# Will this change to a Trainium2 kernel pass its check?

The kernel runs 3 model parts in a row (siglip, confl, internlm) on the 8 cores of one Trainium2 chip. It is written with Tile and Bass and kept as a source tree under src/, which a build step joins into one file. The check builds it, runs it in the instruction-level simulator with the race detector on, and compares the outputs with a reference. The source before the change passes.

## The change

~~~diff
--- a/src/common/attention.py
+++ b/src/common/attention.py
@@ -8,7 +8,6 @@
 def score(nc, a, s, n, i, q, k):
     if n + i > 1:
         nc.tensor.wait_ge(s.at_e, n + i - 1)
-        warm(nc, a, 1, i % 2)
     nc.tensor.matmul(a.f32(i % 2), q(i % 2, i // 2), k(i % 2), start=True, stop=True).then_inc(s.at_s, 1)
 def peak(nc, a, s, n, i):
     nc.vector.wait_ge(s.at_s, n + i + 1)
@@ -20,18 +19,20 @@
         nc.scalar.wait_ge(s.at_t, n + i - 2)
     nc.scalar.activation(a["P"][:, i % 3, :], a.f32(i % 2), ACT.Exp, bias=sm[:, 0:1], accum_out=sm[:, 1:2]).then_inc(s.at_e, 1)
 def scale(nc, a, s, n, i):
-    v, sm, P = nc.vector, a["sm"][:, i % 4, :], a["P"][:, i % 3, :]
+    v, sm = nc.vector, a["sm"][:, i % 4, :]
     v.wait_ge(s.at_e, n + i + 1)
     v.reciprocal(sm[:, 2:3], sm[:, 1:2])
     v.drain()
-    v.tensor_scalar(P, P, sm[:, 2:3], None, ALU.mult).then_inc(s.at_p, 1)
+    if n + i > 2:
+        v.wait_ge(s.at_t, n + i - 2)
+    v.tensor_scalar(a["inverse"][:, i % 3, :], a["ident"][:, :], sm[:, 2:3], None, ALU.mult).then_inc(s.at_p, 1)
 def turn(nc, a, s, n, i):
     t, P, ps = nc.tensor, a["P"][:, i % 3, :], a.f32(5 + i % 2)
     t.wait_ge(s.at_p, n + i + 1)
     if n + i > 1:
         t.wait_ge(s.at_c, n + i - 1)
     for c in range(4):
-        x = t.matmul(ps[:, c * 128 : c * 128 + 128], P[:, c * 128 : c * 128 + 128], a["ident"][:, :], start=True, stop=True, skip_group_check=True)
+        x = t.matmul(ps[:, c * 128 : c * 128 + 128], P[:, c * 128 : c * 128 + 128], a["inverse"][:, i % 3, :], start=True, stop=True, skip_group_check=True)
     x.then_inc(s.at_t, 1)
 def keep(nc, a, s, n, i):
     nc.scalar.wait_ge(s.at_t, n + i + 1)
--- a/src/common/plan.py
+++ b/src/common/plan.py
@@ -32,6 +32,7 @@
     yield chain(67776, 86272, ("hI", [128, 8, 128], BF), ("it1", [128, 384], F), ("it2", [128, 384], F), ("rot", [128, 384], F), ("vN", [128, 128], BF),
                 ("snew", [128, 2], F), ("qb", [128, 256], BF), ("qI", [128, 128, 2], BF), ("sT", [128, 256], F), ("im", [128, 4], F), ("isum", [128, 8], F),
                 ("iP", [128, 2, 128], F), ("iPb", [128, 2, 128], BF), ("idiag", [128, 2, 128], BF), ("iPT", [128, 128, 2], BF), ("mixI", [128, 256], BF))
+    yield chain(68288, 70336, ("inverse", [128, 3, 128], BF))
     yield chain(77536, 86272, ("rowL", [4, 10, 256], BF))
     yield chain(94880, 128480, ("sw_qkv", [128, 3, 9, 144], BF), ("sw_o", [72, 2, 1152], BF), ("sw_up", [128, 9, 538], BF), ("sw_down", [128, 5, 1152], BF))
     yield chain(94464, 102656, ("v0", [128, 32, 128], BF))
--- a/src/internlm/keys.py
+++ b/src/internlm/keys.py
@@ -2,7 +2,7 @@
 GROUP = 8
 def chunk(nc, a, s, stream, c, banks):
     t = nc.tensor
-    t.wait_ge(*stream.at(plan.KEYS + c + c // 4))
+    t.wait_ge(*stream.at(plan.KEYS + c))
     for i in range(2):
         ps, n = a.b16(banks[i]), 2 * c + i
         if n > 1:
--- a/src/internlm/plan.py
+++ b/src/internlm/plan.py
@@ -1,7 +1,7 @@
-KEYS = 42
-W = KEYS + 9
+KEYS = 43
+W = KEYS + 8
 WO, ICOS, ISIN = range(W + 6, W + 9)
-VALS = (KEYS + 4, W + 11, W + 9, W + 10)
+VALS = (KEYS - 1, W + 11, W + 9, W + 10)
 KB, VB = 16, 32
 def vectors(vec, ins):
     for t in range(2):
@@ -9,7 +9,7 @@
 def keys(nc, a, stream, ins, chunks):
     src = ins["internlm_k_past"].rearrange("b k s e -> s (b k) e")
     for c in chunks:
-        stream.load(nc.sync, KEYS + c + c // 4, a["kTc"][:, KB * c : KB * c + KB, :], src[:, KB * c : KB * c + KB, :])
+        stream.load(nc.sync, KEYS + c, a["kTc"][:, KB * c : KB * c + KB, :], src[:, KB * c : KB * c + KB, :])
 def values(nc, a, stream, ins, c):
     src = ins["internlm_v_past"].rearrange("b k s e -> s (b k) e")
     stream.load(nc.sync, VALS[c], a[f"v{c}"][:, :, :], src[:, VB * c : VB * c + VB, :])
--- a/src/schedule.py
+++ b/src/schedule.py
@@ -23,6 +23,7 @@
     vectors.load(nc.scalar, vs, a["rowS"], s.vec_in)
     splan.load(nc, a, stream, ins)
     consts.make(nc, a, s)
+    nc.sync.wait_ge(*stream.at(splan.WV))
     splan.load_rest(nc, a, stream, ins)
     pid = nc.sync.partition_id()
     cplan.load(nc, a, stream, ins, pid)
@@ -30,7 +31,6 @@
     iplan.vectors(vc, ins)
     vectors.load(nc.sync, vt, a["rowT"], s.vec_in3)
     vectors.load_columns(nc.sync, vc, a["colC"], s.vec_in2)
-    iplan.keys(nc, a, stream, ins, range(4))
     nc.tensor.wait_ge(s.con_dve, 1)
     ps, loaded = a.f32(7, vs.w), (s.vec_in, 16 * len(vs.loads))
     vectors.columns(nc, a, vs, a["rowS"], ps, loaded, s.vec_pe, slice(0, 18))
@@ -44,10 +44,10 @@
     nc.sync.wait_ge(s.v_pe, 4)
     iplan.values(nc, a, stream, ins, 0)
     nc.sync.wait_ge(s.vec_pe, 3)
-    for h in range(2):
-        nc.sync.wait_ge(s.gat[h], 16)
-        nc.sync.wait_ge(s.up_pe, 5 * h + 1)
-        iplan.keys(nc, a, stream, ins, range(4 + 2 * h, 6 + 2 * h))
+    for r in range(4):
+        nc.sync.wait_ge(s.gat[r % 2], 16 * (r // 2 + 1))
+        nc.sync.wait_ge(s.up_pe, (1, 6, 11, 15)[r])
+        iplan.keys(nc, a, stream, ins, range(2 * r, 2 * r + 2))
     nc.sync.wait_ge(s.gat[1], 48)
     iplan.weights(nc, a, stream, ins)
     iplan.last(nc, a, stream, ins)
~~~

## Review

The change touches attention, the memory plan, key loads, stream indices and the order of the schedule. How does src/schedule.py order the loads and the compute before the change?

~~~text
$ cat -n src/schedule.py | sed -n '1,80p'
1	from concourse import mybir
2	from src.common import consts, outputs, own, plan, vectors
3	from src.common.arena import Arena
4	from src.common.sems import Sems
5	from src.common.stream import Stream
6	from src.common.warm import table, warm
7	from src.confl import attn, chain, conv, ff, tables
8	from src.confl import plan as cplan
9	from src.confl import qkv as cqkv
10	from src.internlm import keys, mix, scores, spread
11	from src.internlm import plan as iplan
12	from src.internlm import qkv as iqkv
13	from src.siglip import entry
14	from src.siglip import layer as siglip
15	from src.siglip import plan as splan
16	ACT = mybir.ActivationFunctionType
17	BF = mybir.dt.bfloat16
18	TAIL = "junk hI it1 it2 rot vN snew qb qI sT im isum iP iPb idiag iPT hall1 ident ident32 ics iw_qkv kTc xown recv0 sel selg brow st mv tot nw tmp0 normO gsum y1_0 y1_1"
19	LAST = "vN idiag iPT v0 v1 v2 v3 mixI iw_o part0 recv0 perm y1_1 sel y2 y2all"
20	LATER = "y2 y2all mixI y1_0 hI it1 it2 rot vN snew qb qI sT im isum iP iPb idiag iPT".split()
21	def prologue(nc, a, s, stream, ins, vs, vc, vt):
22	    splan.vectors(vs, ins)
23	    vectors.load(nc.scalar, vs, a["rowS"], s.vec_in)
24	    splan.load(nc, a, stream, ins)
25	    consts.make(nc, a, s)
26	    splan.load_rest(nc, a, stream, ins)
27	    pid = nc.sync.partition_id()
28	    cplan.load(nc, a, stream, ins, pid)
29	    cplan.vectors(vc, vt, ins, pid)
30	    iplan.vectors(vc, ins)
31	    vectors.load(nc.sync, vt, a["rowT"], s.vec_in3)
32	    vectors.load_columns(nc.sync, vc, a["colC"], s.vec_in2)
33	    iplan.keys(nc, a, stream, ins, range(4))
34	    nc.tensor.wait_ge(s.con_dve, 1)
35	    ps, loaded = a.f32(7, vs.w), (s.vec_in, 16 * len(vs.loads))
36	    vectors.columns(nc, a, vs, a["rowS"], ps, loaded, s.vec_pe, slice(0, 18))
37	    nc.scalar.wait_ge(s.vec_pe, 1)
38	    nc.scalar.copy(a["biasA"][:, :], ps[:, 0:9])
39	    nc.scalar.copy(a["gainA"][:, :], ps[:, 9:18]).then_inc(s.col_act, 1)
40	    entry.residual_load(nc, a, s, ins, nc.gpsimd.partition_id())
41	    nc.tensor.wait_ge(s.col_act, 1)
42	    vectors.columns(nc, a, vs, a["rowS"], ps, loaded, s.vec_pe, slice(18, None))
43	def later_loads(nc, a, s, stream, ins):
44	    nc.sync.wait_ge(s.v_pe, 4)
45	    iplan.values(nc, a, stream, ins, 0)
46	    nc.sync.wait_ge(s.vec_pe, 3)
47	    for h in range(2):
48	        nc.sync.wait_ge(s.gat[h], 16)
49	        nc.sync.wait_ge(s.up_pe, 5 * h + 1)
50	        iplan.keys(nc, a, stream, ins, range(4 + 2 * h, 6 + 2 * h))
51	    nc.sync.wait_ge(s.gat[1], 48)
52	    iplan.weights(nc, a, stream, ins)
53	    iplan.last(nc, a, stream, ins)
54	    iplan.values(nc, a, stream, ins, 2)
55	    iplan.values(nc, a, stream, ins, 3)
56	    nc.sync.wait_ge(s.dn_pe, 40)
57	    nc.sync.wait_ge(s.conv, 16)
58	    iplan.values(nc, a, stream, ins, 1)
59	def blocks(nc, a, s, stream, vs, vc, vt, full):
60	    S, C = (lambda n: a["vecS"][:, vs.col[n] :]), (lambda n: a["vecC"][:, vc.col[n] :])
61	    C1 = lambda n: C(n)[:, 0:1]
62	    key = lambda c: keys.chunk(nc, a, s, stream, c, (4, 7))
63	    got = lambda h, k, row, factor: chain.collect(nc, a, s, h, k, cplan.ROW[row][1], factor, stream.at(cplan.ROW[row][0]))
64	    take = lambda h: chain.handover(nc, a, s, h, 1, 288, stream.at(splan.BD))
65	    go = lambda h, k, n: chain.settle(nc, a, s, h, k, n)
66	    out = lambda h, k: own.launch(nc, a, s, h, k, 256)
67	    def finish():
68	        vectors.keep(nc, a.f32(7, vs.w), a["vecS"][:, 0 : vs.w], (s.vec_pe, 2), s.vec_dve)
69	        for eng in (nc.scalar, nc.vector, nc.tensor):
70	            eng.wait_ge(s.vec_dve, 1)
71	    siglip.start(nc, a, s, stream, S("b_q"), finish)
72	    siglip.mixes(nc, a, s, stream)
73	    table(nc, a, ACT.Gelu_apprx_tanh, 0)
74	    siglip.collect(nc, a, s, stream, 0)
75	    siglip.settle(nc, a, s, 0)
76	    own.launch(nc, a, s, 0, 0, 288)
77	    nc.tensor.wait_ge(s.at_x, 4)
78	    tables.norms(nc, a, s, stream)
79	    nc.vector.wait_ge(s.tab_act, 7)
80	    nc.tensor.wait_ge(s.tab_act, 7)
~~~

The answer: the prologue issues four key chunks on sync at line 33 and later_loads issues the rest behind gat and up_pe waits. In what order does blocks run the key chunks?

~~~text
$ cat -n src/schedule.py | sed -n '80,159p'
80	    nc.tensor.wait_ge(s.tab_act, 7)
81	    siglip.collect(nc, a, s, stream, 1)
82	    up_bias = a["vecS"][:, vs.col["b_up"] : vs.col["b_up"] + 4], S("b_up_t")
83	    siglip.up(nc, a, s, stream, 0, up_bias, {0: lambda: siglip.settle(nc, a, s, 1), 1: lambda: own.launch(nc, a, s, 1, 0, 288)})
84	    vectors.columns(nc, a, vt, a["rowT"], a.f32(4, 15), (s.vec_in3, 16), s.vec_pe)
85	    vectors.keep(nc, a.f32(4, 15), a["taps"][:, :], (s.vec_pe, 3), s.vec_dve)
86	    vectors.keep(nc, a["colC"][:, 0 : vc.w], a["vecC"][:, 0 : vc.w], (s.vec_in2, 16 * len(vc.loads)), s.vec_dve)
87	    for eng in (nc.scalar, nc.vector):
88	        eng.wait_ge(s.vec_dve, 3)
89	    tables.expand(nc, a, s, stream, a["taps"])
90	    siglip.down(nc, a, s, stream, 0, {})
91	    siglip.up(nc, a, s, stream, 1, up_bias, {2: lambda: take(0), 4: lambda: go(0, 1, 0)})
92	    siglip.down(nc, a, s, stream, 1, {1: lambda: out(0, 1)})
93	    table(nc, a, ACT.Silu, 1)
94	    tables.turn(nc, a, s)
95	    up1 = lambda h, hooks: ff.up(nc, a, s, stream, h, "f1", 10 + 4 * h, 2, C("b_f1up"), cplan.F1UP, hooks)
96	    down1 = lambda h, hooks: ff.down(nc, a, s, stream, h, "f1", 10 + 4 * h, (24 + 4 * h, 18 + 4 * h, 6), cplan.F1DOWN, hooks)
97	    up1(0, {2: lambda: take(1), 3: lambda: go(1, 1, 0)})
98	    down1(0, {0: lambda: out(1, 1)})
99	    nc.tensor.wait_ge(s.tab_dve, 3)
100	    key(0)
101	    up1(1, {1: lambda: got(0, 2, "b_f1down", 0.5), 2: lambda: go(0, 2, 1), 3: lambda: own.launch(nc, a, s, 0, 2, 256, False)})
102	    down1(1, {})
103	    cqkv.project(nc, a, s, stream, 0, 3, (26, 6), C1, {1: lambda: got(1, 2, "b_f1down", 0.5), 2: lambda: go(1, 2, 1)})
104	    out(1, 2)
105	    cqkv.rotate(nc, a, s, 0)
106	    cqkv.project(nc, a, s, stream, 1, 3, (26, 6), C1)
107	    table(nc, a, ACT.Exp, 2)
108	    cqkv.rotate(nc, a, s, 1)
109	    for h in range(2):
110	        outputs.send(nc, s, full[0], a[f"y0_{h}"][:, :], h, s.yout0)
111	    attn.run(nc, a, s, stream, 8, 4, (32, 26, 6))
112	    table(nc, a, ACT.Sigmoid, 3)
113	    for h in range(2):
114	        got(h, 3, "b_o", 1.0)
115	        go(h, 3, 2)
116	        out(h, 3)
117	    key(1)
118	    nc.tensor.wait_ge(s.dn_act, 30)
119	    nc.tensor.wait_ge(s.dn_dve, 10)
120	    conv.glu(nc, a, s, stream, 0, 4, C1)
121	    key(2)
122	    conv.glu(nc, a, s, stream, 1, 4, C1)
123	    table(nc, a, ACT.Silu, 4)
124	    nc.tensor.wait_ge(s.kt_act, 6)
125	    iqkv.fold(nc, a, s, stream, C("ilm_g0"), 0)
126	    conv.taps(nc, a, s)
127	    iqkv.fold(nc, a, s, stream, C("ilm_g1"), 1)
128	    for c in (3, 4):
129	        keys.chunk(nc, a, s, stream, c, (2, 3))
130	    conv.norm(nc, a, s, C1)
131	    nc.tensor.wait_ge(s.kt_act, 10)
132	    for j, h in enumerate((1, 0)):
133	        conv.project(nc, a, s, stream, h, (40 + 4 * j, 30 + 2 * j, 10 + 2 * j), {})
134	    nc.tensor.wait_ge(s.cv_dve, 4)
135	    for h in (1, 0):
136	        got(h, 4, "b_pw2", 1.0)
137	        go(h, 4, 3)
138	        out(h, 4)
139	        key(6 - h)
140	    up2 = lambda j, h, hooks: ff.up(nc, a, s, stream, h, "f2", 18 + 4 * j, 5, C("b_f2up"), cplan.F2UP, hooks)
141	    down2 = lambda j, h, hooks, later=None: ff.down(nc, a, s, stream, h, "f2", 18 + 4 * j, (48 + 4 * j, 34 + 4 * j, 14), cplan.F2DOWN, hooks, later)
142	    up2(0, 1, {})
143	    down2(0, 1, {})
144	    up2(1, 0, {3: lambda: got(1, 5, "b_f2down", 0.5)})
145	    def last_norm():
146	        own.average(nc, a, s, 1, 5)
147	        chain.final(nc, a, s, 1, 5)
148	        spread.square(nc, a, s)
149	    def last_spread():
150	        spread.average(nc, a, s, 11)
151	        spread.normalize(nc, a, s)
152	    rest = []
153	    down2(1, 0, {0: last_norm, 2: last_spread}, rest)
154	    spread.launch(nc, a, s)
155	    nc.gpsimd.wait_ge(s.gat[1], 96)
156	    for send in rest:
157	        send()
158	    key(7)
159	def tail(nc, a, s, stream, full):
~~~

The change also gives a new tensor called inverse a place at 68288. Which tensors lie at 68288 to 70336 and how does the plan place them?

~~~text
$ cat -n src/common/plan.py | sed -n '1,80p'
1	from concourse import mybir
2	BF, F = mybir.dt.bfloat16, mybir.dt.float32
3	SLAB = 208896
4	def chain(o, end, *items):
5	    out = {}
6	    for name, shape, dtype in items:
7	        n = 4 if dtype == F else 2
8	        for s in shape[1:]:
9	            n *= s
10	        out[name] = (o, shape, dtype)
11	        o += -(-n // 32) * 32
12	    assert o <= end, (items[0][0], o, end)
13	    return out
14	def tables():
15	    yield chain(0, 2176, ("ident", [128, 128], BF), ("sel", [128, 2, 32], BF), ("gsum", [128, 128], F), ("selg", [4, 128], BF), ("perm", [128, 128], BF),
16	                ("fold", [128, 32], F), ("ident32", [128, 128], F), ("junk", [128, 8], F))
17	    yield chain(2176, 11072, ("biasA", [128, 9], BF), ("gainA", [128, 9], F), ("colC", [128, 96], BF), ("vecS", [128, 64], F), ("vecC", [128, 96], F), ("taps", [128, 15], F),
18	                ("brow", [4, 8, 288], BF), ("qkvb", [128, 6], F))
19	    yield chain(11072, 22528, ("xown", [128, 2, 288], F), ("xn0", [128, 288], BF), ("xn1", [128, 288], BF), ("tmp0", [128, 288], F), ("tmp1", [128, 288], F),
20	                ("normO", [128, 2, 256], BF), ("hsend0", [128, 288], BF), ("hsend1", [128, 288], BF), ("st", [128, 2, 6], F),
21	                ("mv", [128, 2, 2], F), ("tot", [128, 2, 4], F), ("nw", [128, 2, 2, 4], F), ("y0_0", [128, 288], BF), ("y0_1", [128, 288], BF), ("y1_0", [128, 256], BF), ("y1_1", [128, 256], BF), ("y2", [128, 256], BF))
22	    yield chain(22528, 55296, ("hall0", [128, 8, 288], BF), ("hall1", [128, 8, 288], BF), ("part0", [128, 2, 1152], BF), ("part1", [128, 2, 1152], BF),
23	                ("recv0", [128, 2, 1152], BF), ("recv1", [128, 2, 1152], BF), ("hid0", [128, 5, 256], BF), ("hid1", [128, 5, 256], BF))
24	    yield chain(22528, 50176, ("h1", [128, 9, 512], BF), ("xnat", [128, 4, 1152], BF), ("xn1_0", [128, 1152], BF), ("xn1_1", [128, 1152], BF),
25	                ("st1", [128, 4, 3, 6], F), ("mv1", [128, 4, 2], F), ("nx1", [128, 2, 2], F), ("nw1", [128, 2, 2, 2], F), ("x64", [64, 1152], BF))
26	    yield chain(50176, 55296, ("y2all", [128, 8, 256], BF))
27	    yield chain(55296, 67776, ("qT", [128, 2, 512], BF), ("kT", [128, 2, 512], BF), ("V", [128, 4, 144], BF), ("P", [128, 3, 512], BF),
28	                ("PT", [128, 2, 512], BF), ("mixT", [128, 2, 512], BF), ("sm", [128, 4, 4], F))
29	    yield chain(67776, 86272, ("cs", [128, 2, 4, 32], BF), ("cexp", [128, 8, 128], BF), ("cosT", [128, 512], BF), ("sinT", [128, 512], BF), ("swap", [128, 128], BF),
30	                ("diag", [128, 15, 128], BF), ("uT", [128, 526], BF), ("qraw", [128, 512], BF), ("kraw", [128, 512], BF), ("vraw", [128, 2, 256], BF), ("rt", [128, 2, 256], F),
31	                ("sig", [128, 2, 256], F), ("cst", [128, 4, 6], F), ("cmv", [128, 4, 2], F), ("csq", [128, 2, 4], F), ("ctot", [128, 2, 4], F), ("cstall", [128, 8, 8], F), ("cn", [128, 4, 128], BF))
32	    yield chain(67776, 86272, ("hI", [128, 8, 128], BF), ("it1", [128, 384], F), ("it2", [128, 384], F), ("rot", [128, 384], F), ("vN", [128, 128], BF),
33	                ("snew", [128, 2], F), ("qb", [128, 256], BF), ("qI", [128, 128, 2], BF), ("sT", [128, 256], F), ("im", [128, 4], F), ("isum", [128, 8], F),
34	                ("iP", [128, 2, 128], F), ("iPb", [128, 2, 128], BF), ("idiag", [128, 2, 128], BF), ("iPT", [128, 128, 2], BF), ("mixI", [128, 256], BF))
35	    yield chain(77536, 86272, ("rowL", [4, 10, 256], BF))
36	    yield chain(94880, 128480, ("sw_qkv", [128, 3, 9, 144], BF), ("sw_o", [72, 2, 1152], BF), ("sw_up", [128, 9, 538], BF), ("sw_down", [128, 5, 1152], BF))
37	    yield chain(94464, 102656, ("v0", [128, 32, 128], BF))
38	    yield chain(144864, 153056, ("v1", [128, 32, 128], BF))
39	    yield chain(102656, 110848, ("iw_o", [128, 2, 2048], BF))
40	    yield chain(112096, 128480, ("v2", [128, 32, 128], BF), ("v3", [128, 32, 128], BF))
41	    yield chain(128480, 175584, ("cw_f1up", [128, 8, 512], BF), ("cw_f1down", [128, 4, 1024], BF), ("cw_qkv", [128, 3, 8, 128], BF), ("cw_o", [128, 1, 1024], BF),
42	                ("cw_pw1", [128, 2, 8, 128], BF), ("cw_pw2", [128, 1, 1024], BF), ("cw_f2up", [128, 8, 512], BF), ("cw_f2down", [128, 4, 1024], BF))
43	    yield chain(128480, 144864, ("iw_qkv", [128, 16, 512], BF))
44	    yield chain(175584, SLAB, ("kTc", [128, 128, 128], BF), ("ics", [128, 2, 64], BF))
45	    yield chain(55296, 67776, ("rowS", [1, 5632], BF))
46	    yield chain(191968, 208352, ("rowT", [1, 1920], BF), ("sg_qkv", [128, 3, 9, 144], BF))
47	    yield chain(86272, 94464, ("normS", [128, 2, 288], BF), ("normL", [128, 8, 256], BF))
~~~

The stream indices move in this change. How does Stream.load map an index to a queue and a semaphore, and what does at return?

~~~text
$ cat -n src/common/stream.py | sed -n '1,60p'
1	RING = 16
2	class Stream:
3	    def __init__(self, tc):
4	        self.ring = [tc.alloc_semaphore(f"load{i}") for i in range(RING)]
5	    def at(self, i):
6	        return self.ring[i % RING], 16 * (i // RING + 1)
7	    def load(self, eng, i, out, in_):
8	        if i >= RING:
9	            eng.wait_ge(self.ring[i % RING], 16 * (i // RING))
10	        eng.dma_start(out=out, in_=in_).then_inc(self.ring[i % RING], 16)
~~~

The change places inverse at 68288 to 69056 (3 times 128 times 2 bytes), inside cexp (68288 to 70336) and hI (67776 to 69824); a load past index 15 first waits for the load 16 earlier on its ring semaphore. The stream makes every index a ring slot and a threshold, so the numbering decides which earlier load a later one waits for. Which indices and engines does src/siglip/plan.py use, and what does WV name?

~~~text
$ cat -n src/siglip/plan.py | sed -n '1,60p'
1	from src.siglip.config import DH
2	X0, X1, X2, X3, WQ, WK, WV, WO, UP, DOWN, DOWN_T, BO, BD, GM, BM = range(15)
3	def vectors(vec, ins):
4	    g = lambda n: ins[f"siglip_{n}"]
5	    for n in ("b_a", "g_a"):
6	        vec.add(n, g(n), 9)
7	    for n in ("b_q", "b_k", "b_v"):
8	        vec.add(n, g(n), 1, 2)
9	    vec.add("b_up", g("b_up")[0:512], 4)
10	    vec.add("b_up_t", g("b_up")[512:538])
11	def rows(w, k):
12	    return w.rearrange("(p c) n -> p c n", c=k)
13	def load(nc, a, stream, ins):
14	    g = lambda n: ins[f"siglip_{n}"]
15	    x = g("x").rearrange("(t p) n -> p t n", p=128)
16	    for t in range(4):
17	        stream.load(nc.sync, X0 + t, a["xnat"][:, t, :], x[:, t, :])
18	    for i, n in enumerate(("w_q", "w_k", "w_v")):
19	        stream.load(nc.sync, WQ + i, a["sw_qkv"][:, i, :, :], rows(g(n), 9))
20	def load_rest(nc, a, stream, ins):
21	    g = lambda n: ins[f"siglip_{n}"]
22	    put = lambda i, out, in_: stream.load(nc.sync, i, out, in_)
23	    put(WO, a["sw_o"][:, :, :], g("w_o").rearrange("(h p) n -> p h n", p=DH))
24	    put(UP, a["sw_up"][:, :, :], rows(g("w_up"), 9))
25	    put(DOWN, a["sw_down"][:, 0:4, :], rows(g("w_down")[0:512, :], 4))
26	    put(DOWN_T, a["sw_down"][0:26, 4, :], g("w_down")[512:538, :])
27	    for i, n in ((BO, "b_o"), (BD, "b_down"), (GM, "g_m"), (BM, "b_m")):
28	        put(i, a["brow"][:, i - BO, :], g(n).rearrange("(g w) -> g w", g=4))
~~~

Which indices and engines does src/confl/plan.py use?

~~~text
$ cat -n src/confl/plan.py | sed -n '1,60p'
1	from concourse import bass
2	(F1UP, F1DOWN, WQ, WK, WV, WO, COS, SIN, B_F1, B_O, PW1U, PW1G, PW2, B_PW2, F2UP, F2DOWN, B_F2, NORMS) = range(15, 33)
3	ROW = {"b_f1down": (B_F1, 4), "b_o": (B_O, 5), "b_pw2": (B_PW2, 6), "b_f2down": (B_F2, 7)}
4	NORM = ("f1", "a", "c", "f2", "out")
5	def vectors(vec, row, ins, pid):
6	    g = lambda n: ins[f"confl_{n}"]
7	    for n in ("b_f1up", "b_f2up"):
8	        vec.add(n, g(n), 4)
9	    for n in ("b_q", "b_k", "b_v", "g_dw", "b_dw"):
10	        vec.add(n, g(n))
11	    for i, n in enumerate(("b_u", "b_gate")):
12	        vec.add(n, g("b_pw1")[bass.ds(pid * 128 + 1024 * i, 128)])
13	    row.add("taps", g("taps").rearrange("j c -> (j c)"), 1, 15)
14	def rows(w, k):
15	    return w.rearrange("(p c) n -> p c n", c=k)
16	def load(nc, a, stream, ins, pid):
17	    g = lambda n: ins[f"confl_{n}"]
18	    put = lambda i, out, in_: stream.load(nc.sync, i, out, in_)
19	    row = lambda n: put(ROW[n][0], a["brow"][:, ROW[n][1], 0:256], g(n).rearrange("(g w) -> g w", g=4))
20	    put(F1UP, a["cw_f1up"][:, :, :], rows(g("w_f1up"), 8))
21	    put(F1DOWN, a["cw_f1down"][:, :, :], rows(g("w_f1down"), 4))
22	    for i, n in enumerate("qkv"):
23	        put(WQ + i, a["cw_qkv"][:, i, :, :], rows(g(f"w_{n}"), 8))
24	    put(WO, a["cw_o"][:, :, :], rows(g("w_o"), 1))
25	    for i, n in enumerate(("cos", "sin")):
26	        put(COS + i, a["cs"][:, i, :, :], g(n).rearrange("(p t) e -> p t e", t=4))
27	    row("b_f1down")
28	    row("b_o")
29	    for i in range(2):
30	        put(PW1U + i, a["cw_pw1"][:, i, :, :], rows(g("w_pw1"), 8)[:, :, bass.ds(pid * 128 + 1024 * i, 128)])
31	    put(PW2, a["cw_pw2"][:, :, :], rows(g("w_pw2"), 1))
32	    row("b_pw2")
33	    put(F2UP, a["cw_f2up"][:, :, :], rows(g("w_f2up"), 8))
34	    put(F2DOWN, a["cw_f2down"][:, :, :], rows(g("w_f2down"), 4))
35	    row("b_f2down")
36	    for i, n in enumerate(NORM):
37	        for j in range(2):
38	            put(NORMS + 2 * i + j, a["rowL"][:, 2 * i + j, :], g(("g_", "b_")[j] + n).rearrange("(g w) -> g w", g=4))
~~~

The plan shows inverse in the bytes of cexp and hI. Which semaphores does src/common/attention.py use between scale, turn and the later steps before the change?

~~~text
$ cat -n src/common/attention.py | sed -n '1,80p'
1	from concourse import mybir
2	from src.common.warm import warm
3	ALU = mybir.AluOpType
4	ACT = mybir.ActivationFunctionType
5	AX = mybir.AxisListType
6	COMBOS = 8
7	PV = ((2, 3), (4, 7))
8	def score(nc, a, s, n, i, q, k):
9	    if n + i > 1:
10	        nc.tensor.wait_ge(s.at_e, n + i - 1)
11	        warm(nc, a, 1, i % 2)
12	    nc.tensor.matmul(a.f32(i % 2), q(i % 2, i // 2), k(i % 2), start=True, stop=True).then_inc(s.at_s, 1)
13	def peak(nc, a, s, n, i):
14	    nc.vector.wait_ge(s.at_s, n + i + 1)
15	    nc.vector.tensor_reduce(a["sm"][:, i % 4, 0:1], a.f32(i % 2), AX.X, ALU.max, negate=True).then_inc(s.at_m, 1)
16	def power(nc, a, s, n, i):
17	    sm = a["sm"][:, i % 4, :]
18	    nc.scalar.wait_ge(s.at_m, n + i + 1)
19	    if n + i > 2:
20	        nc.scalar.wait_ge(s.at_t, n + i - 2)
21	    nc.scalar.activation(a["P"][:, i % 3, :], a.f32(i % 2), ACT.Exp, bias=sm[:, 0:1], accum_out=sm[:, 1:2]).then_inc(s.at_e, 1)
22	def scale(nc, a, s, n, i):
23	    v, sm, P = nc.vector, a["sm"][:, i % 4, :], a["P"][:, i % 3, :]
24	    v.wait_ge(s.at_e, n + i + 1)
25	    v.reciprocal(sm[:, 2:3], sm[:, 1:2])
26	    v.drain()
27	    v.tensor_scalar(P, P, sm[:, 2:3], None, ALU.mult).then_inc(s.at_p, 1)
28	def turn(nc, a, s, n, i):
29	    t, P, ps = nc.tensor, a["P"][:, i % 3, :], a.f32(5 + i % 2)
30	    t.wait_ge(s.at_p, n + i + 1)
31	    if n + i > 1:
32	        t.wait_ge(s.at_c, n + i - 1)
33	    for c in range(4):
34	        x = t.matmul(ps[:, c * 128 : c * 128 + 128], P[:, c * 128 : c * 128 + 128], a["ident"][:, :], start=True, stop=True, skip_group_check=True)
35	    x.then_inc(s.at_t, 1)
36	def keep(nc, a, s, n, i):
37	    nc.scalar.wait_ge(s.at_t, n + i + 1)
38	    if n + i > 1:
39	        nc.scalar.wait_ge(s.at_v, n + i - 1)
40	    nc.scalar.copy(a["PT"][:, i % 2, :], a.f32(5 + i % 2)).then_inc(s.at_c, 1)
41	def region(a, i, dh, rows):
42	    lo = rows * (i % 2)
43	    return a.bank[PV[i // 4][i % 2]][lo : lo + dh, 0:256]
44	def weigh(nc, a, s, n, i, v, dh, rows):
45	    nc.tensor.wait_ge(s.at_c, n + i + 1)
46	    c0 = (i // 2 % 2) * 128
47	    po = region(a, i, dh, rows)[:, c0 : c0 + 128]
48	    for c in range(4):
49	        x = nc.tensor.matmul(po, v(c, i % 2), a["PT"][:, i % 2, c * 128 : c * 128 + 128], start=c == 0, stop=c == 3, skip_group_check=True)
50	    x.then_inc(s.at_v, 1)
51	def out(nc, a, s, n, i, mix, bias, dh, rows):
52	    nc.vector.wait_ge(s.at_v, n + i + 1)
53	    nc.vector.tensor_scalar(mix(i % 2, i // 4), region(a, i, dh, rows), bias(i % 2), None, ALU.add).then_inc(s.at_x, 1)
54	def run(nc, a, s, n, q, k, v, mix, bias, dh, rows, idle):
55	    score(nc, a, s, n, 0, q, k)
56	    peak(nc, a, s, n, 0)
57	    power(nc, a, s, n, 0)
58	    score(nc, a, s, n, 1, q, k)
59	    peak(nc, a, s, n, 1)
60	    warm(nc, a, idle, PV[0][0])
61	    for i in range(COMBOS + 1):
62	        if i < COMBOS:
63	            if i + 1 < COMBOS:
64	                power(nc, a, s, n, i + 1)
65	            scale(nc, a, s, n, i)
66	            if i + 2 < COMBOS:
67	                score(nc, a, s, n, i + 2, q, k)
68	                peak(nc, a, s, n, i + 2)
69	            turn(nc, a, s, n, i)
70	            keep(nc, a, s, n, i)
71	        if i:
72	            weigh(nc, a, s, n, i - 1, v, dh, rows)
73	            if (i - 1) % 4 > 1:
74	                out(nc, a, s, n, i - 1, mix, bias, dh, rows)
~~~

Open hazards: inverse at 68288 against cexp and hI; the sync wait at WV; indices 42 to 50; keys 4 to 6 over rowT and sg_qkv; counts of gat and up_pe. Which engine writes cexp in src/confl/tables.py, who reads it, and which waits stand there?

~~~text
$ cat -n src/confl/tables.py | sed -n '1,60p'
1	from concourse import mybir
2	from src.common import vectors
3	from src.confl import plan
4	from src.confl.config import TAPS
5	ALU = mybir.AluOpType
6	def expand(nc, a, s, stream, taps):
7	    v, cs, ident = nc.vector, a["cs"], a["ident"]
8	    for i in range(2):
9	        v.wait_ge(*stream.at(plan.COS + i))
10	        for t in range(4):
11	            e = a["cexp"][:, 4 * i + t, :].rearrange("p (h z e) -> p h z e", h=2, z=2)
12	            src = cs[:, i, t, :].unsqueeze(1).broadcast_to([128, 2, 32])
13	            v.tensor_scalar(e[:, :, 0, :], src, -1.0 if i else 1.0, None, ALU.mult)
14	            x = v.tensor_copy(e[:, :, 1, :], src)
15	    x.then_inc(s.tab_dve, 1)
16	    sw = a["swap"][:, :].rearrange("p (b z e) -> p b z e", b=2, z=2)
17	    idv = ident[:, :].rearrange("p (b z e) -> p b z e", b=2, z=2)
18	    for z in range(2):
19	        v.tensor_copy(sw[:, :, z, :], idv[:, :, 1 - z, :])
20	    for j in range(TAPS):
21	        v.tensor_scalar(a["diag"][:, j, :], ident[:, :], taps[:, j : j + 1], None, ALU.mult)
22	    v.memset(a["uT"][:, :], 0.0).then_inc(s.tab_dve, 1)
23	def turn(nc, a, s):
24	    t, v = nc.tensor, nc.vector
25	    t.wait_ge(s.tab_dve, 1)
26	    for n in range(8):
27	        x = t.transpose(a.b16(7)[:, n * 128 : n * 128 + 128], a["cexp"][:, n, :], a["ident"][:, :])
28	    x.then_inc(s.tab_pe, 1)
29	    v.wait_ge(s.tab_pe, 8)
30	    for i, dst in enumerate((a["cosT"], a["sinT"])):
31	        x = v.tensor_copy(dst[:, :].rearrange("e (p t) -> e t p", t=4), a.b16(7)[:, 512 * i : 512 * i + 512].rearrange("e (t p) -> e t p", t=4))
32	    x.then_inc(s.tab_dve, 1)
33	def norms(nc, a, s, stream):
34	    loaded = [stream.at(plan.NORMS + i) for i in range(10)]
35	    vectors.spread(nc, a, (4, 7, 4, 7), a["rowL"][:, 0:8, :], a["normL"], loaded, (s.tab_pe, 2), (s.tab_act, 2))
36	    nc.tensor.wait_ge(s.tab_act, 5)
37	    vectors.spread(nc, a, (4,), a["rowL"][:, 8:10, :], a["normO"], (), (s.tab_pe, 6), (s.tab_act, 6))
~~~

The changed later_loads waits on gat at 16 and 32 and on up_pe at 1, 6, 11 and 15. Which lines raise or await gat, up_pe and at_t?

~~~text
$ grep -rnE '\b(gat|up_pe|at_t|vec_in3|v_pe)\b' src
src/schedule.py:31:    vectors.load(nc.sync, vt, a["rowT"], s.vec_in3)
src/schedule.py:44:    nc.sync.wait_ge(s.v_pe, 4)
src/schedule.py:48:        nc.sync.wait_ge(s.gat[h], 16)
src/schedule.py:49:        nc.sync.wait_ge(s.up_pe, 5 * h + 1)
src/schedule.py:51:    nc.sync.wait_ge(s.gat[1], 48)
src/schedule.py:84:    vectors.columns(nc, a, vt, a["rowT"], a.f32(4, 15), (s.vec_in3, 16), s.vec_pe)
src/schedule.py:155:    nc.gpsimd.wait_ge(s.gat[1], 96)
src/schedule.py:184:        for sem, n in ((s.gat[1], 96), (s.y_dve, 3), (s.yout0, 16 * 8), (s.il_dve, 1), (s.dn_act, 42), (s.dn_dve, 14), (s.up_act, 26), *(stream.at(iplan.ISIN + c) for c in range(4))):
src/internlm/spread.py:29:    exchange.gather(nc, s, a["hall1"][:, :, 0:256], a["hsend1"][:, 0:256], s.gat[1])
src/internlm/qkv.py:18:    v.wait_ge(s.gat[1], ARRIVE * arrived)
src/internlm/qkv.py:19:    nc.scalar.wait_ge(s.gat[1], ARRIVE * arrived)
src/common/mlp.py:7:    t.wait_ge(s.gat[h], ARRIVE * arrived)
src/common/mlp.py:15:        i.then_inc(s.up_pe, 1)
src/common/mlp.py:16:        nc.scalar.wait_ge(s.up_pe, n + m + 1)
src/common/own.py:51:    exchange.gather(nc, s, a[f"hall{h}"][:, :, 0:W], a[f"hsend{h}"][:, 0:W], s.gat[h])
src/common/own.py:53:        nc.gpsimd.wait_ge(s.gat[h], ARRIVE * (k + 1))
src/common/attention.py:20:        nc.scalar.wait_ge(s.at_t, n + i - 2)
src/common/attention.py:35:    x.then_inc(s.at_t, 1)
src/common/attention.py:37:    nc.scalar.wait_ge(s.at_t, n + i + 1)
src/common/sems.py:1:LOCAL = """up_pe up_act dn_pe dn_act dn_dve
src/common/sems.py:2:at_s at_m at_e at_p at_t at_c at_v at_x
src/common/sems.py:3:con_pool con_dve col_act fin fin1 fin2 res_in vec_in2 vec_in3 n1_dve n1_pe n1_evd n1_act qk_pe qk_dve qk_act v_pe v_act v_dve res_pe res_act
src/common/sems.py:17:        self.gat, self.sct = (self.gat0, self.gat1), ((self.sct00, self.sct01), (self.sct10, self.sct11))
src/confl/conv.py:14:    t.wait_ge(s.gat[h], ARRIVE * arrived)
src/confl/qkv.py:12:    t.wait_ge(s.gat[h], ARRIVE * arrived)
src/siglip/layer.py:35:    nc.gpsimd.wait_ge(s.v_pe, 4)
src/siglip/qkv.py:62:        x.then_inc(s.v_pe, 1)
src/siglip/qkv.py:64:        eng.wait_ge(s.v_pe, u + 1)
~~~

Found: vector writes cexp after at_v 8 in out and inverse again after tab_pe 8; sync reaches v_pe 4 and vec_pe 3 before any key load. How many pieces per up does src/common/mlp.py raise?

~~~text
$ cat -n src/common/mlp.py | sed -n '1,55p'
1	from concourse import mybir
2	from src.common import exchange, tokens
3	from src.common.exchange import ARRIVE
4	ACT = mybir.ActivationFunctionType
5	def up(nc, a, s, h, n, K, w, sizes, func, bias, arrived, loaded, hooks):
6	    t, hall, hid = nc.tensor, a[f"hall{h}"], a[f"hid{h}"]
7	    t.wait_ge(s.gat[h], ARRIVE * arrived)
8	    t.wait_ge(*loaded)
9	    for m, rows in enumerate(sizes):
10	        ps = a.f32((n + m) % 2, 256)
11	        if n + m > 1:
12	            t.wait_ge(s.up_act, n + m - 1)
13	        for c in range(K):
14	            i = t.matmul(ps[0:rows, :], w(c, m), tokens.half(hall, c), start=c == 0, stop=c == K - 1)
15	        i.then_inc(s.up_pe, 1)
16	        nc.scalar.wait_ge(s.up_pe, n + m + 1)
17	        nc.scalar.activation(hid[0:rows, m, :], ps[0:rows, :], func, bias=bias(m)[0:rows, 0:1]).then_inc(s.up_act, 1)
18	        hooks.get(m, lambda: None)()
19	def pieces(D):
20	    return [(u, lo, min(512, D - lo)) for u in range(2) for lo in range(0, D, 512)]
21	def down(nc, a, s, h, n, D, lhs, sizes, w, ready, loaded, both, hooks, later=None):
22	    t, part, count = nc.tensor, a[f"part{h}"], len(pieces(D)) // 2
23	    t.wait_ge(*loaded)
24	    t.wait_ge(s.dn_act, n[1])
25	    t.wait_ge(s.dn_dve, n[2])
26	    for q, (u, lo, cols) in enumerate(pieces(D)):
27	        ps, dve = a.f32(2 + q % 2, cols), both and q % 2
28	        if q > 1:
29	            t.wait_ge(*((s.dn_dve, n[2] + q // 2) if dve else (s.dn_act, n[1] + (q // 2 if both else q - 1))))
30	        for m, rows in enumerate(sizes):
31	            if q == 0 or (u == 1 and lo == 0):
32	                t.wait_ge(*ready[m] if q == 0 else ready[-1])
33	            i = t.matmul(ps, lhs(m, u), w[0:rows, m, lo : lo + cols], start=m == 0, stop=m == len(sizes) - 1)
34	        i.then_inc(s.dn_pe, 1)
35	        eng = nc.vector if dve else nc.scalar
36	        eng.wait_ge(s.dn_pe, n[0] + q + 1)
37	        out = part[:, u, lo : lo + cols]
38	        (eng.tensor_copy(out, ps) if dve else eng.copy(out, ps)).then_inc(s.dn_dve if dve else s.dn_act, 1)
39	        hooks.get(q, lambda: None)()
40	        if q % count == count - 1:
41	            u and hooks.get("last", lambda: None)()
42	            copies = n[1] + (q // 2 if both else q) + 1, n[2] + ((q + 1) // 2 if both else 0)
43	            send = lambda u=u, copies=copies: scatter(nc, a, s, h, u, D, copies)
44	            send() if later is None else later.append(send)
45	def scatter(nc, a, s, h, u, D, copies):
46	    nc.gpsimd.wait_ge(s.dn_act, copies[0])
47	    nc.gpsimd.wait_ge(s.dn_dve, copies[1])
48	    exchange.scatter(nc, s, a[f"recv{h}"][:, u : u + 1, 0:D], a[f"part{h}"][:, u : u + 1, 0:D], s.sct[h][u])
~~~

The gat count comes from exchange.gather, which own.py and spread.py call. What does src/common/exchange.py add, on which engine, and what is ARRIVE?

~~~text
$ cat -n src/common/exchange.py | sed -n '1,60p'
1	ARRIVE = 16
2	def gather(nc, s, out, src, sem):
3	    return nc.gpsimd.remote_dma_broadcast_einops(out, src, remote_sem=sem, local_sem=s.sent, repeat="R p f -> S p R f")
4	def scatter(nc, s, out, src, sem):
5	    return nc.gpsimd.remote_dma_broadcast_einops(out, src, remote_sem=sem, local_sem=s.sent, rearrange="R (S i) u f -> S (R i) u f")
6	def credit(nc, s, sem, *bufs):
7	    i = nc.gpsimd.remote_sem_update_broadcast(sem, s.sent, release=list(bufs))
8	    assert i.ins.remote_sem_inc() == ARRIVE, i.ins.remote_sem_inc()
~~~

Found: gathers add 16, and up pieces number 5, 5, 4 and 4. src/internlm/qkv.py waits on gat at lines 18 and 19. Open: whether vector and scalar alone write hI. What does that file do with hI?

~~~text
$ cat -n src/internlm/qkv.py | sed -n '1,62p'
1	from concourse import mybir
2	from src.common import tokens
3	from src.common.exchange import ARRIVE
4	from src.internlm import plan
5	from src.internlm.config import K
6	ALU = mybir.AluOpType
7	AX = mybir.AxisListType
8	def fold(nc, a, s, stream, gains, t):
9	    v = nc.vector
10	    for i in range(3):
11	        v.wait_ge(*stream.at(plan.W + 2 * i + t))
12	    for c in range(8):
13	        w = a["iw_qkv"][:, 8 * t + c, :]
14	        x = v.tensor_scalar(w, w, gains[:, c : c + 1], None, ALU.mult)
15	    x.then_inc(s.il_fold, 1)
16	def project(nc, a, s, arrived, hook):
17	    t, v, hI = nc.tensor, nc.vector, a["hI"]
18	    v.wait_ge(s.gat[1], ARRIVE * arrived)
19	    nc.scalar.wait_ge(s.gat[1], ARRIVE * arrived)
20	    for half, eng, sem in ((0, v, s.il_dve), (1, nc.scalar, s.il_act)):
21	        for c in range(4 * half, 4 * half + 4):
22	            out, src = hI[:, c, :].rearrange("p (r i) -> p r i", r=8), tokens.tile(a["hall1"], c, 1)
23	            x = eng.copy(out, src) if half else eng.tensor_copy(out, src)
24	        x.then_inc(sem, 1)
25	    t.wait_ge(s.il_dve, 2)
26	    t.wait_ge(s.il_act, 1)
27	    t.wait_ge(s.il_fold, 2)
28	    for c in range(K):
29	        x = t.matmul(a.f32(0), hI[:, c % 8, :], a["iw_qkv"][:, c, :], start=c == 0, stop=c == K - 1)
30	        c == 11 and hook()
31	    x.then_inc(s.il_pe, 1)
32	def rotate(nc, a, s, stream):
33	    t, v, ps = nc.tensor, nc.vector, a.f32(0)
34	    v.wait_ge(*stream.at(plan.ICOS))
35	    v.wait_ge(*stream.at(plan.ISIN))
36	    v.wait_ge(s.il_pe, 2)
37	    qk = ps[:, 0:384].rearrange("p (n z e) -> p n z e", n=3, z=2)
38	    cos, sin = (a["ics"][:, i, :].unsqueeze(1).broadcast_to([128, 3, 64]) for i in range(2))
39	    t1, t2, rot = (a[n][:, :].rearrange("p (n z e) -> p n z e", n=3, z=2) for n in ("it1", "it2", "rot"))
40	    for z in range(2):
41	        v.tensor_tensor(t1[:, :, z, :], qk[:, :, z, :], cos, ALU.mult)
42	        v.tensor_tensor(t2[:, :, z, :], qk[:, :, 1 - z, :], sin, ALU.mult)
43	    v.tensor_copy(a["vN"][:, :], ps[:, 384:512])
44	    v.drain()
45	    for z in range(2):
46	        v.tensor_tensor(rot[:, :, z, :], t1[:, :, z, :], t2[:, :, z, :], ALU.add if z else ALU.subtract)
47	    v.drain()
48	    v.tensor_copy(a["qb"][:, :], a["rot"][:, 0:256]).then_inc(s.il_dve, 1)
49	    t.wait_ge(s.il_dve, 3)
50	    pt = a.b16(1, 256)
51	    for g in range(2):
52	        x = t.transpose(pt[:, g * 128 : g * 128 + 128], a["qb"][:, g * 128 : g * 128 + 128], a["ident"][:, :])
53	    x.then_inc(s.il_pe, 1)
54	    k = a["rot"][:, 256:384].unsqueeze(1).broadcast_to([128, 2, 128])
55	    prod = a["it1"][:, 0:256].rearrange("p (g e) -> p g e", g=2)
56	    v.tensor_tensor(prod, a["rot"][:, 0:256].rearrange("p (g e) -> p g e", g=2), k, ALU.mult)
57	    v.wait_ge(s.il_pe, 3)
58	    v.drain()
59	    v.tensor_copy(a["qI"][:, :, :], pt.rearrange("p (g b) -> p b g", g=2)).then_inc(s.il_dve, 1)
60	    v.tensor_reduce(a["snew"][:, :], prod, AX.X, ALU.add)
~~~

Rounding of the bf16 inverse stays open.

## Verdict

1. The change scales in the transposing matmul by a diagonal "inverse", drops a warm call, renumbers loads, holds load_rest behind WV and defers keys 0 to 3.
2. inverse takes 68288 to 69056, inside cexp and hI. Siglip's reads precede cexp writes: out makes vector wait at_v 8, behind the turns on tensor. tables.turn has vector wait tab_pe 8 before the second pass. hI is written in iqkv.project by vector and scalar; keep (at_t) and out (at_v) put both behind the last turn.
3. Slot i%3: vector waits at_t n+i-2, the turn of i-3; power waits likewise for P. turn waits at_p, which follows at_e. The drain still stands before tensor_scalar.
4. score, which loses the warm call, starts its bank with start=True.
5. Indices: NORMS ends at 41, v0 is 42, keys 43 to 50, W 51, v1 62: no duplicates, and ring predecessors are issued earlier on sync.
6. Keys 4 to 6, over rowT and sg_qkv, still follow v_pe 4 and vec_pe 3. Keys 0 to 3 start at 175584, alone in the plan.
7. Queue order: up_pe 1, 6, 11, 15 and gat 16, 32 need steps up to line 101, whose first piece raises up_pe to 15; key(0) at line 100 needs the first round alone. WV is issued before its wait. No cycle.
8. The heaviest risk is rounding of the bf16 inverse: the result is likely within tolerance, but the tolerance was not read.

Forecast: passes.

## The check

~~~text
tile_stack_siglip_confl_internlm.py: 37 modules, 1354 lines
Relative error of output 0 in the simulator: 3.649e-03
Relative error of output 1 in the simulator: 4.975e-03
Relative error of output 2 in the simulator: 6.442e-03
1 passed
~~~

## What the pass rests on

The check passed with errors of 3.649e-03 to 6.442e-03. The wait on at_p in turn and the three slots of inverse are the candidates to break. Which files under lib/concourse name the race detector and its messages?

~~~text
$ grep -rnE 'RaceCondition|race_detect|uninitialized' lib/concourse
(library or docs, not printed)
~~~

The search pointed to lib/concourse/race_detector.pyi, where RaceCondition stands at line 41 and a RaceCondition rule near line 141. Does the stub say that the detector orders accesses by waits or by simulated time?

~~~text
$ cat -n lib/concourse/race_detector.pyi | sed -n '1,80p'
(library or docs, not printed)
~~~

The search pointed to lines 680 and 684 of lib/concourse/bass_interp.py, where an error is judged as a RaceCondition or not. Which error is reported when a race and another error both arise in one run?

~~~text
$ cat -n lib/concourse/bass_interp.py | sed -n '655,720p'
(library or docs, not printed)
~~~

Whether the detector orders by waits or by simulated time stays open, and which error wins was not shown. Chosen is the slot count of inverse: in the siglip pass scale(1) waits for at_e, raised ahead of keep(0), and has no at_t wait. With one slot, does the detector name vector's write against tensor's read in turn(0)?

The three slots of inverse let vector write the diagonal of one combination while tensor still reads that of the one before. The at_e and at_t waits in scale(i) cover turn(i-2) and turn(i-3), not turn(i-1). With a single slot, scale(1) in the siglip pass writes the bytes that turn(0) reads: it waits for at_e of power(1), which scalar issues before keep(0), and has no at_t wait. The run should stop in the first siglip attention pass with a data race.

~~~diff
--- a/src/common/attention.py
+++ b/src/common/attention.py
@@ -25,14 +25,14 @@
     v.drain()
     if n + i > 2:
         v.wait_ge(s.at_t, n + i - 2)
-    v.tensor_scalar(a["inverse"][:, i % 3, :], a["ident"][:, :], sm[:, 2:3], None, ALU.mult).then_inc(s.at_p, 1)
+    v.tensor_scalar(a["inverse"][:, 0, :], a["ident"][:, :], sm[:, 2:3], None, ALU.mult).then_inc(s.at_p, 1)
 def turn(nc, a, s, n, i):
     t, P, ps = nc.tensor, a["P"][:, i % 3, :], a.f32(5 + i % 2)
     t.wait_ge(s.at_p, n + i + 1)
     if n + i > 1:
         t.wait_ge(s.at_c, n + i - 1)
     for c in range(4):
-        x = t.matmul(ps[:, c * 128 : c * 128 + 128], P[:, c * 128 : c * 128 + 128], a["inverse"][:, i % 3, :], start=True, stop=True, skip_group_check=True)
+        x = t.matmul(ps[:, c * 128 : c * 128 + 128], P[:, c * 128 : c * 128 + 128], a["inverse"][:, 0, :], start=True, stop=True, skip_group_check=True)
     x.then_inc(s.at_t, 1)
 def keep(nc, a, s, n, i):
     nc.scalar.wait_ge(s.at_t, n + i + 1)
~~~

The build should accept the kernel and the run should stop with a RaceCondition on the bytes of inverse, between vector's tensor_scalar in scale and tensor's matmul in turn, likely on several cores.

~~~text
tile_stack_siglip_confl_internlm.py: 37 modules, 1354 lines
E   concourse.bass_interp.WorkerRaceCondition: Worker process crashed during simulation: 1 (exit code 1), 2 (exit code 1), 3 (exit code 1), 4 (exit code 1), 5 (exit code 1), 6 (exit code 1), 7 (exit code 1), 8 (exit code 1)
E   Worker 1 raised bass_rust.RaceCondition: Single-core race (core 0)
E   WRITE(timed_kernel/inverse_186) without proper synchronization with prior op READ(timed_kernel/inverse_186) which is PE instruction #257, but this WRITE is only synchronized with PE instructions through #253.
E   Prior Instruction I-835 :  PE Matmult out=[dt.float32@bank5_set+384:[[512, 128], [1, 128]]] in=[dt.bfloat16@timed_kernel/inverse_186_set:[[384, 128], [1, 128]], dt.bfloat16@timed_kernel/P_148_set+384:[[1536, 128], [1, 128]]] start_tensor_calc=True stop_tensor_calc=True tile_size=(128, 128) tile_position=(0, 0)  update:S[at_t]++1 layer=timed_kernel
E   Current Instruction I-843 : DVE TensorScalarPtr out=[dt.bfloat16@timed_kernel/inverse_186_set:[[384, 128], [1, 128]]] in=[dt.bfloat16@timed_kernel/ident_94_set:[[128, 128], [1, 128]], dt.float32@timed_kernel/sm_151_set+6:[[16, 128], [1, 1]]] op0=AluOpType.mult reverse0=False op1=AluOpType.bypass reverse1=False apply_transpose=False is_tensor_scalar_addr=False is_scalar_tensor_tensor=False is_tensor_tensor_scan=False negate_second_output=False  update:S[at_p]++1 layer=timed_kernel
E   Prior READ AP: PhysicalAccessPattern(ap=[[384, 128], [1, 128]], offset=0, dtype=dt.bfloat16, dynamic_ap_info=None, memref='timed_kernel/inverse_186', memsetref='timed_kernel/inverse_186_set', shape_register=None, bass_ap=None)
E   Current WRITE AP: PhysicalAccessPattern(ap=[[384, 128], [1, 128]], offset=0, dtype=dt.bfloat16, dynamic_ap_info=None, memref='timed_kernel/inverse_186', memsetref='timed_kernel/inverse_186_set', shape_register=None, bass_ap=None)
E   Shadow view of prior READ:486
E   Shadow view of current WRITE:486
E   Prior Instruction Traceback:
E     File "test_sim_stack_siglip_confl_internlm.py", line 1161, in test_tile_stack_siglip_confl_internlm
E       _rtest()
E     File "test_sim_stack_siglip_confl_internlm.py", line 867, in test_tile_stack_siglip_confl_internlm
E       _ret = tile_stack_siglip_confl_internlm_kernel(tc, ins, outs)
E     File "src/main.py:6, in tile_stack_siglip_confl_internlm_kernel
E       schedule__run(tc, ins, outs)
E     File "src/schedule.py:183, in schedule__run
E       schedule__blocks(nc, a, s, stream, vs, vc, vt, full)
E     File "src/schedule.py:72, in schedule__blocks
E       siglip_layer__mixes(nc, a, s, stream)
E     File "src/siglip/layer.py:44, in siglip_layer__mixes
E       common_attention__run(nc, a, s, 0, q, k, v, mix, bias, siglip_config__DH, 0, 12)
E     File "src/common/attention.py:70, in common_attention__run
E       common_attention__turn(nc, a, s, n, i)
E     File "src/common/attention.py:35, in common_attention__turn
E       x = t.matmul(ps[:, c * 128 : c * 128 + 128], P[:, c * 128 : c * 128 + 128], a["inverse"][:, 0, :], start=True, stop=True, skip_group_check=True)
E   Current Instruction Traceback:
E     File "test_sim_stack_siglip_confl_internlm.py", line 1161, in test_tile_stack_siglip_confl_internlm
E       _rtest()
E     File "test_sim_stack_siglip_confl_internlm.py", line 867, in test_tile_stack_siglip_confl_internlm
E       _ret = tile_stack_siglip_confl_internlm_kernel(tc, ins, outs)
E     File "src/main.py:6, in tile_stack_siglip_confl_internlm_kernel
E       schedule__run(tc, ins, outs)
E     File "src/schedule.py:183, in schedule__run
E       schedule__blocks(nc, a, s, stream, vs, vc, vt, full)
E     File "src/schedule.py:72, in schedule__blocks
E       siglip_layer__mixes(nc, a, s, stream)
E     File "src/siglip/layer.py:44, in siglip_layer__mixes
E       common_attention__run(nc, a, s, 0, q, k, v, mix, bias, siglip_config__DH, 0, 12)
E     File "src/common/attention.py:66, in common_attention__run
...
E     File "src/common/attention.py:28, in common_attention__scale
E       v.tensor_scalar(a["inverse"][:, 0, :], a["ident"][:, :], sm[:, 2:3], None, common_attention__ALU.mult).then_inc(s.at_p, 1)
E   caused by RuntimeError: in instruction I-843: OpDebugInfo(OpDebugInfoData { op_name: None, tensorizer_id: None, filename: Some("tile_stack_siglip_confl_internlm.py"), lineno: Some(323), bass_funcname: Some("common_attention__scale"), kernel_name: Some("test_tile_stack_siglip_confl_internlm:timed_kernel"), 
E   (The other workers' errors are in this exception's `raised`, and on stderr.)
1 failed
~~~

## Why

In src/common/attention.py, scale writes the diagonal into slot i % 3 of inverse and turn reads it after at_p. Scale's waits put it behind turn(i-2), since scalar runs keep(i-2) ahead of power(i), but they do not cover turn(i-1). With three slots the check passed; with one slot and the same waits the run stopped with a RaceCondition in the siglip pass: vector's write in scale(1) against tensor's read in turn(0). The runs do not isolate scale's own at_t wait, whether two slots suffice, the overlap with cexp and hI, the dropped warm call, the renumbered and later loads, or the WV wait. In these runs, three attention slots in rotation held (P before the change, P and inverse after), while inverse in one slot, under the waits of the version that passed, failed.

Read before the verdict: src/schedule.py:1-80, src/schedule.py:80-159, src/common/plan.py:1-80, src/common/stream.py:1-60, src/siglip/plan.py:1-60, src/confl/plan.py:1-60, src/common/attention.py:1-80, src/confl/tables.py:1-60, src/common/mlp.py:1-55, src/common/exchange.py:1-60, src/internlm/qkv.py:1-62.
